# Will this change to a Trainium2 kernel pass its check?

The kernel runs 3 model parts in a row (bertl, olmo1, exaone) on the 8 cores of one Trainium2 chip. It is written with Tile and Bass and kept as a source tree under src/, which a build step joins into one file. The check builds it, runs it in the instruction-level simulator with the race detector on, and compares the outputs with a reference. The source before the change passes.

## The change

~~~diff
--- a/src/bertl/close.py
+++ b/src/bertl/close.py
@@ -1,7 +1,7 @@
 from src.bertl.config import A, B, EPS
 from src.common import rows
-from src.common.base import ALU, P
-from src.common.order import end
+from src.common.base import P
+from src.common.order import after, end
 def run(k, name, chunks):
     nc, t, g = k.nc, k.t, A if name == "A" else B
     ve, pe = k.ve[3], k.pe[3]
@@ -9,21 +9,20 @@
     z, y0, tmp = (t[f"b_{n}{name}"] for n in ("z", "y0", "st"))
     each = 8 // len(chunks)
     with k.section(f"b_close{name}") as ends:
+        rows.add_rows(k, bank, g.width, t[f"b_x1{name}"], t[f"b_bd{name}"])
         blocks = g.width // P
         for b in range(blocks):
             for r in range(8):
                 for q in range(g.parts):
                     c = q * blocks + b
                     src = t[chunks[c // each]][:].rearrange("p r (b c) -> p r b c", c=g.tok)
-                    ins = nc.tensor.matmul(bank[q * g.tok : (q + 1) * g.tok, b * P : (b + 1) * P], src[:, r, c % each, :], t["ident"][:], start=r == 0, stop=r == 7)
+                    ins = nc.tensor.matmul(bank[q * g.tok : (q + 1) * g.tok, b * P : (b + 1) * P], src[:, r, c % each, :], t["ident"][:], start=False, stop=r == 7, skip_group_check=True)
         pe.up(ins)
-        nc.vector.wait_ge(pe.sem, pe.n)
-        ve.up(nc.vector.tensor_tensor(z[:], bank[:, 0 : g.width], z[:], ALU.add))
-        nc.vector.wait_ge(ve.sem, ve.n)
-        mean, rstd = rows.stats(k, z[:], g, tmp[:], sbank, EPS)
-        rows.center(k, y0[:], z[:], mean, rstd)
-        rows.gain(k, y0[:], y0[:], t[f"b_gm{name}"][:], t[f"b_bm{name}"][:])
+        after(nc.vector, pe)
+        rowz = bank[:, 0 : g.width]
+        mean, rstd = rows.stats(k, rowz, g, tmp[:], sbank, EPS)
+        rows.apply(k, y0[:], rowz, mean, rstd, t[f"b_gm{name}"][:], t[f"b_bm{name}"][:], z[:])
         end(ends, ve, z, y0, tmp, bank, sbank, t[f"b_gm{name}"], t[f"b_bm{name}"], t["eps5"])
-        end(ends, pe, *(t[c] for c in chunks), t["ident"], t[g.mean])
+        end(ends, pe, *(t[c] for c in chunks), t["ident"], t[g.mean], t[f"b_x1{name}"], t[f"b_bd{name}"])
         end(ends, k.po[2], t["half"])
 
--- a/src/bertl/out.py
+++ b/src/bertl/out.py
@@ -1,38 +1,32 @@
 from src.bertl.config import EPS, GROUPS
 from src.common import rows
-from src.common.base import ALU
-from src.common.order import end
+from src.common.order import after, end
 BANKS = {"A": (0, 1, 2), "B": (3, 4, 5)}
 def project(k):
     nc, t, made = k.nc, k.t, k.pe[0]
     with k.section("b_project") as ends:
         for name, g in GROUPS:
+            rows.add_rows(k, k.bank[BANKS[name][0]], g.width, t[f"b_xo{name}"], t[f"b_bo{name}"])
+        for name, g in GROUPS:
             col = 0 if name == "A" else 64
             bank = k.bank[BANKS[name][0]]
             for r in range(8):
                 for q in range(g.parts):
-                    ins = nc.tensor.matmul(bank[q * g.tok : (q + 1) * g.tok, 0 : g.width], t["b_got"][:, r, col : col + g.tok], t[f"b_wo{r // 2}"][:, r % 2, q * g.width : (q + 1) * g.width], start=r == 0, stop=r == 7)
+                    ins = nc.tensor.matmul(bank[q * g.tok : (q + 1) * g.tok, 0 : g.width], t["b_got"][:, r, col : col + g.tok], t[f"b_wo{r // 2}"][:, r % 2, q * g.width : (q + 1) * g.width], start=False, stop=r == 7, skip_group_check=True)
             made.up(ins)
-            end(ends, made, bank)
-        end(ends, made, t["b_got"], *(t[f"b_wo{i}"] for i in range(4)))
+            end(ends, made, bank, t[f"b_xo{name}"], t[f"b_bo{name}"])
+        end(ends, made, t["b_got"], t["ident"], *(t[f"b_wo{i}"] for i in range(4)))
 def norm(k, name, g):
     nc, t = k.nc, k.t
     ve, pe = k.ve[3], k.pe[3]
     bank, sbank, fbank = (k.bank[i] for i in BANKS[name])
     z, x1, tmp = (t[f"b_{n}{name}"] for n in ("z", "x1", "st"))
     with k.section(f"b_norm{name}") as ends:
-        ve.up(nc.vector.tensor_tensor(z[:], t[f"b_xo{name}"][:], t[f"b_bo{name}"][:], ALU.add))
-        nc.vector.wait_ge(ve.sem, ve.n)
-        ve.up(nc.vector.tensor_tensor(z[:], bank[:, 0 : g.width], z[:], ALU.add))
-        nc.vector.wait_ge(ve.sem, ve.n)
-        mean, rstd = rows.stats(k, z[:], g, tmp[:], sbank, EPS)
-        rows.center(k, x1[:], z[:], mean, rstd)
-        rows.gain(k, x1[:], x1[:], t[f"b_ga{name}"][:], t[f"b_ba{name}"][:])
+        rowz = bank[:, 0 : g.width]
+        mean, rstd = rows.stats(k, rowz, g, tmp[:], sbank, EPS)
+        rows.apply(k, x1[:], rowz, mean, rstd, t[f"b_ga{name}"][:], t[f"b_ba{name}"][:], z[:])
         rows.flip(k, t[f"b_x1t{name}"][:], x1[:], fbank, g.width)
-        flipped = ve.n
-        ve.up(nc.vector.tensor_tensor(z[:], x1[:], t[f"b_bd{name}"][:], ALU.add))
-        end(ends, ve, t[f"b_x1t{name}"], at=flipped)
-        end(ends, ve, z, x1, tmp, bank, sbank, fbank, *(t[f"b_{n}{name}"] for n in ("xo", "bo", "ga", "ba", "bd")), t["eps5"])
+        end(ends, ve, z, x1, tmp, t[f"b_x1t{name}"], bank, sbank, fbank, t[f"b_ga{name}"], t[f"b_ba{name}"], t["eps5"])
         end(ends, pe, t["ident"], t[g.mean])
         end(ends, k.po[2], t["half"])
 
--- a/src/common/rows.py
+++ b/src/common/rows.py
@@ -1,5 +1,6 @@
 from dataclasses import dataclass
 from src.common.base import ALU
+from src.common.order import after
 @dataclass(frozen=True)
 class Group:
     tok: int
@@ -12,29 +13,31 @@
     nc, t, ve, pe, po = k.nc, k.t, k.ve[3], k.pe[3], k.po[2]
     st, mv, m, r = tmp[:, 0:6], tmp[:, 6:8], tmp[:, 8:10], tmp[:, 10:11]
     ve.up(nc.vector.bn_stats(st, z))
-    nc.vector.wait_ge(ve.sem, ve.n)
+    after(nc.vector, ve)
     ve.up(nc.vector.bn_aggr(mv, st))
-    nc.vector.wait_ge(ve.sem, ve.n)
+    after(nc.vector, ve)
     ve.up(nc.vector.scalar_tensor_tensor(mv[:, 1:2], mv[:, 0:1], mv[:, 0:1], mv[:, 1:2], ALU.mult, ALU.add))
-    nc.tensor.wait_ge(ve.sem, ve.n)
+    after(nc.tensor, ve)
     pe.up(nc.tensor.matmul(bank[:, 0:2], t[g.mean][:], mv, start=True, stop=True))
-    nc.vector.wait_ge(pe.sem, pe.n)
+    after(nc.vector, pe)
     ve.up(nc.vector.tensor_tensor(m, bank[:, 0:2], t[eps][:], ALU.add))
-    nc.vector.wait_ge(ve.sem, ve.n)
+    after(nc.vector, ve)
     ve.up(nc.vector.scalar_tensor_tensor(r, m[:, 0:1], m[:, 0:1], m[:, 1:2], ALU.mult, ALU.subtract, reverse1=True))
-    nc.gpsimd.wait_ge(ve.sem, ve.n)
+    after(nc.gpsimd, ve)
     po.up(nc.gpsimd.tensor_tensor(r, r, t["half"][:], ALU.pow))
-    nc.vector.wait_ge(po.sem, po.n)
     return m[:, 0:1], r
-def center(k, out, z, mean, rstd):
-    ve = k.ve[3]
-    ve.up(k.nc.vector.tensor_scalar(out, z, mean, rstd, ALU.subtract, ALU.mult))
-    k.nc.vector.wait_ge(ve.sem, ve.n)
-def gain(k, out, z, g, b):
-    ve = k.ve[3]
-    ve.up(k.nc.vector.tensor_tensor(out, z, g, ALU.mult))
-    k.nc.vector.wait_ge(ve.sem, ve.n)
-    ve.up(k.nc.vector.tensor_tensor(out, out, b, ALU.add))
+def apply(k, out, z, mean, rstd, gain, bias, scratch):
+    nc, ve = k.nc, k.ve[3]
+    ve.up(nc.vector.scalar_tensor_tensor(scratch, z, mean, gain, ALU.subtract, ALU.mult))
+    after(nc.vector, ve)
+    after(nc.vector, k.po[2])
+    if bias is None:
+        ve.up(nc.vector.tensor_scalar(out, scratch, rstd, None, ALU.mult))
+    else:
+        ve.up(nc.vector.scalar_tensor_tensor(out, scratch, rstd, bias, ALU.mult, ALU.add))
+def add_rows(k, bank, width, *tensors):
+    for i, x in enumerate(tensors):
+        k.nc.tensor.matmul(bank[:, 0:width], k.t["ident"][:], x[:], start=i == 0, stop=False, skip_group_check=True)
 def flip(k, out, src, bank, width):
     nc, t, ve, pe = k.nc, k.t, k.ve[3], k.pe[3]
     n = width // 128
--- a/src/olmo1/enter.py
+++ b/src/olmo1/enter.py
@@ -1,5 +1,6 @@
 from src.common import rows
-from src.common.order import end
+from src.common.base import ALU
+from src.common.order import after, end
 from src.olmo1.config import ENTRY, EPS
 def run(k):
     nc, t = k.nc, k.t
@@ -7,7 +8,8 @@
     y, n0 = t["b_y0A"], t["o_n0"]
     with k.section("o_enter") as ends:
         mean, rstd = rows.stats(k, y[:], ENTRY, t["o_st0"][:], k.bank[2], EPS)
-        rows.center(k, n0[:], y[:], mean, rstd)
+        after(nc.vector, k.po[2])
+        ve.up(nc.vector.tensor_scalar(n0[:], y[:], mean, rstd, ALU.subtract, ALU.mult))
         rows.flip(k, t["o_nt"][:], n0[:], k.bank[5], 512)
         end(ends, ve, y, n0, t["o_nt"], t["o_st0"], k.bank[2], k.bank[5], t["eps6"])
         end(ends, pe, t["ident"], t["mean2"])
--- a/src/olmo1/ffn.py
+++ b/src/olmo1/ffn.py
@@ -1,32 +1,40 @@
 from src.common.base import ACT, ALU, P
-from src.common.order import end
+from src.common.order import after, end
 def gate_up(k, name, lo, hi):
     nc, t = k.nc, k.t
-    gated, upped = k.pe[0], k.pe[1]
+    made = {"g": k.pe[0], "u": k.pe[1]}
     acted, done = k.ac[0], k.ve[0]
     hg, hid, sg = t[f"o_hg{name}"], t["o_hid"], t["o_sg"]
     with k.section(f"o_up{name}{lo}") as ends:
-        for i, j in enumerate(range(lo, hi)):
-            pair = k.bank[2 * (j % 2)], k.bank[2 * (j % 2) + 1]
-            for bank, n, count, free in ((pair[0], "g", gated, acted), (pair[1], "u", upped, done)):
-                if i >= 2:
-                    nc.tensor.wait_ge(free.sem, i - 1)
-                for kt in range(16):
-                    q, b = divmod(kt, 4)
-                    at = b * P + q * 32
-                    ins = nc.tensor.matmul(bank[:, 0:256], t[f"o_w{n}{kt // 2}"][:, kt % 2, j * P : (j + 1) * P], hg[:, :, at : at + 32], start=kt == 0, stop=kt == 15)
-                count.up(ins)
-            nc.scalar.wait_ge(gated.sem, i + 1)
-            if i >= 2:
-                nc.scalar.wait_ge(done.sem, i - 1)
-            acted.up(nc.scalar.activation(sg[:, j % 2, :], pair[0][:, 0:256], ACT.Silu))
-            nc.vector.wait_ge(upped.sem, i + 1)
-            nc.vector.wait_ge(acted.sem, i + 1)
-            done.up(nc.vector.tensor_tensor(hid[:, j, :], pair[1][:, 0:256], sg[:, j % 2, :], ALU.mult))
-        end(ends, upped, hg, *(t[f"o_w{n}{i}"] for n in "gu" for i in range(8)))
-        used = {j % 2 for j in range(lo, hi)}
-        end(ends, acted, *(k.bank[2 * u] for u in used))
-        end(ends, done, hid, sg, *(k.bank[2 * u + 1] for u in used))
+        used = set()
+        for u in range(lo, hi):
+            j, n = u // 2, "gu"[u % 2]
+            bank, free = k.bank[u % 4], (acted, done)[u % 2]
+            if u - 4 >= lo:
+                nc.tensor.wait_ge(free.sem, free.n - 1)
+            for kt in range(16):
+                q, b = divmod(kt, 4)
+                at = b * P + q * 32
+                ins = nc.tensor.matmul(bank[:, 0:256], t[f"o_w{n}{kt // 2}"][:, kt % 2, j * P : (j + 1) * P], hg[:, :, at : at + 32], start=kt == 0, stop=kt == 15)
+            made[n].up(ins)
+            used.add((n, u % 4))
+            if n == "g":
+                after(nc.scalar, made["g"])
+                if u - 3 >= lo:
+                    nc.scalar.wait_ge(done.sem, done.n - 1)
+                acted.up(nc.scalar.activation(sg[:, j % 2, :], bank[:, 0:256], ACT.Silu))
+            else:
+                after(nc.vector, made["u"])
+                if u > lo:
+                    after(nc.vector, acted)
+                done.up(nc.vector.tensor_tensor(hid[:, j, :], bank[:, 0:256], sg[:, j % 2, :], ALU.mult))
+        last = made["gu"[(hi - 1) % 2]]
+        end(ends, last, hg)
+        for n in {n for n, _ in used}:
+            end(ends, made[n], *(t[f"o_w{n}{i}"] for i in range(8)))
+            end(ends, acted if n == "g" else done, sg, *(k.bank[b] for m, b in used if m == n))
+        if done.n:
+            end(ends, done, hid)
 def down(k, name, lo, hi):
     nc, t = k.nc, k.t
     made, by_ve, by_ac = k.pe[2], k.ve[1], k.ac[1]
@@ -49,6 +57,7 @@
                 by_ac.up(nc.scalar.copy(to[:, :, c % 8, :], src))
         end(ends, made, hid, *(t[f"o_wd{j}"] for j in range(8)))
         n = min(hi - lo, 4)
-        end(ends, by_ve, out, *(k.bank[i] for i in range(1, n, 2)))
+        if n > 1:
+            end(ends, by_ve, out, *(k.bank[i] for i in range(1, n, 2)))
         end(ends, by_ac, out, *(k.bank[i] for i in range(0, n, 2)))
 
--- a/src/olmo1/out.py
+++ b/src/olmo1/out.py
@@ -1,33 +1,34 @@
 from src.common import rows
-from src.common.base import ALU
-from src.common.order import end
+from src.common.order import after, end
 from src.olmo1.config import EPS, G
 BANKS = {"A": (0, 1, 2), "B": (3, 4, 7)}
 def project(k):
     nc, t, made = k.nc, k.t, k.pe[0]
     with k.section("o_project") as ends:
+        for name in "AB":
+            rows.add_rows(k, k.bank[BANKS[name][0]], 512, t[f"o_yd{name}"])
         for name, col in (("A", 0), ("B", 32)):
             bank = k.bank[BANKS[name][0]]
             for i in range(16):
                 h, r = divmod(i, 8)
                 for q in range(4):
-                    ins = nc.tensor.matmul(bank[q * 32 : q * 32 + 32, :], t[f"o_got{h}"][:, r, col : col + 32], t[f"o_wo{2 * r + h}"][:, q * 512 : q * 512 + 512], start=i == 0, stop=i == 15)
+                    ins = nc.tensor.matmul(bank[q * 32 : q * 32 + 32, :], t[f"o_got{h}"][:, r, col : col + 32], t[f"o_wo{2 * r + h}"][:, q * 512 : q * 512 + 512], start=False, stop=i == 15, skip_group_check=True)
             made.up(ins)
-            end(ends, made, bank)
-        end(ends, made, t["o_got0"], t["o_got1"], *(t[f"o_wo{i}"] for i in range(16)))
+            end(ends, made, bank, t[f"o_yd{name}"])
+        end(ends, made, t["o_got0"], t["o_got1"], t["ident"], *(t[f"o_wo{i}"] for i in range(16)))
 def norm(k, name):
     nc, t = k.nc, k.t
-    ve, pe = k.ve[3], k.pe[3]
+    ve, pe, kept = k.ve[3], k.pe[3], k.ac[3]
     bank, sbank, fbank = (k.bank[i] for i in BANKS[name])
     x1, h2, tmp = (t[f"o_{n}{name}"] for n in ("x1", "h2", "st"))
     with k.section(f"o_norm{name}") as ends:
-        ve.up(nc.vector.tensor_tensor(x1[:], bank[:], t[f"o_yd{name}"][:], ALU.add))
-        nc.vector.wait_ge(ve.sem, ve.n)
-        mean, rstd = rows.stats(k, x1[:], G, tmp[:], sbank, EPS)
-        rows.center(k, h2[:], x1[:], mean, rstd)
-        ve.up(nc.vector.tensor_tensor(h2[:], h2[:], t["o_gm"][:], ALU.mult))
+        mean, rstd = rows.stats(k, bank[:], G, tmp[:], sbank, EPS)
+        rows.apply(k, h2[:], bank[:], mean, rstd, t["o_gm"][:], None, t["o_u"][:])
+        after(nc.scalar, ve)
+        kept.up(nc.scalar.copy(x1[:], bank[:]))
         rows.flip(k, t[f"o_ht{name}"][:], h2[:], fbank, 512)
-        end(ends, ve, x1, h2, tmp, t[f"o_ht{name}"], bank, sbank, fbank, t[f"o_yd{name}"], t["o_gm"], t["eps6"])
+        end(ends, ve, h2, tmp, t[f"o_ht{name}"], sbank, fbank, t["o_u"], t["o_gm"], t["eps6"])
+        end(ends, kept, x1, bank)
         end(ends, pe, t["ident"], t["mean4"])
         end(ends, k.po[2], t["half"])
 
--- a/src/olmo1/plan.py
+++ b/src/olmo1/plan.py
@@ -22,6 +22,7 @@
     rows += [(f"o_wu{i}", (67 + 4 * i) * KB, (P, 2, 1024), BF, "o_qkv", "o_upB") for i in range(8)]
     rows += [(f"o_wd{j}", (99 + 4 * j) * KB, (P, 2048), BF, "o_ffnA", "o_downB") for j in range(8)]
     rows += [("o_gm", 175 * KB, (P, 512), BF, "o_attend", "o_out"), ("o_hid", 131 * KB, (P, 8, 256), BF, "o_ffnA", "o_downB")]
+    rows += [("o_u", 195 * KB, (P, 512), F32, "o_out", "o_out")]
     rows += [("o_sg", 163 * KB, (P, 2, 256), BF, "o_ffnA", "o_upB")]
     for i, n in enumerate("AB"):
         rows += [
--- a/src/schedule.py
+++ b/src/schedule.py
@@ -28,8 +28,8 @@
     b_loads.second(k)
     o_loads.projections(k)
     b_flip.run(k)
+    b_attend.run(k)
     o_tables.run(k)
-    b_attend.run(k)
     with meeting(k, [t["b_got"]]) as m:
         scatter(m, 0, t["b_got"][:], t["b_mix"][:])
     o_fold.run(k, "q")
@@ -107,51 +107,51 @@
 def group_b(k):
     t = k.t
     e_loads.small(k)
-    o_ffn.gate_up(k, "B", 0, 1)
+    o_ffn.gate_up(k, "B", 0, 2)
     o_close.run(k, "A")
     with meeting(k, [t["e_xg"]], "e") as m:
         e_qkv.enter(k)
         gather(m, 0, t["e_xg"][:], t["e_xs"][:])
-    o_ffn.gate_up(k, "B", 1, 3)
+    o_ffn.gate_up(k, "B", 2, 5)
     e_qkv.run(k)
-    o_ffn.gate_up(k, "B", 3, 4)
+    o_ffn.gate_up(k, "B", 5, 8)
     e_attend.turn(k)
-    o_ffn.gate_up(k, "B", 4, 5)
+    o_ffn.gate_up(k, "B", 8, 9)
     e_attend.scores(k)
     e_loads.tiles(k, "e_wg", "exaone_w_gate")
-    o_ffn.gate_up(k, "B", 5, 6)
+    o_ffn.gate_up(k, "B", 9, 12)
     e_attend.flip(k)
-    o_ffn.gate_up(k, "B", 6, 7)
     e_attend.mix(k)
     e_loads.tiles(k, "e_wu", "exaone_w_up")
-    o_ffn.gate_up(k, "B", 7, 8)
-    e_loads.tiles(k, "e_wd", "exaone_w_down")
+    o_ffn.gate_up(k, "B", 12, 13)
     with meeting(k, [t["e_parts0"]], "e") as m:
         e_out.partial(k, "a", "e_wo", 2, "e_mT")
         gather(m, 0, t["e_parts0"][:], t["e_part"][:])
+    o_ffn.gate_up(k, "B", 13, 16)
+    send_rows(k, "A")
+    e_loads.tiles(k, "e_wd", "exaone_w_down")
+    store_rows(k, "A")
+    e_out.total(k, "a", "e_parts0")
+    o_ffn.down(k, "B", 0, 2)
+    e_out.add_norm(k, "a", 16)
     with meeting(k, [t["o_yg0"]]) as m:
-        o_ffn.down(k, "B", 0, 4)
-        o_ffn.down(k, "B", 4, 8)
+        o_ffn.down(k, "B", 2, 6)
+        e_ffn.run(k)
+        o_ffn.down(k, "B", 6, 8)
         scatter(m, 0, t["o_yg0"][:], t["o_yp0"][:])
-    e_out.total(k, "a", "e_parts0")
-    o_ffn.down(k, "B", 8, 10)
-    e_out.add_norm(k, "a", 16)
-    o_ffn.down(k, "B", 10, 12)
-    e_ffn.run(k)
-    o_ffn.down(k, "B", 12, 14)
     with meeting(k, [t["e_parts1"]], "e") as m:
         e_out.partial(k, "m", "e_wd", 4, "e_hid")
         gather(m, 0, t["e_parts1"][:], t["e_part"][:])
     with meeting(k, [t["o_yg1"]]) as m:
+        o_ffn.down(k, "B", 8, 13)
+        e_out.total(k, "m", "e_parts1")
+        o_ffn.down(k, "B", 13, 14)
+        e_out.add_norm(k, "m", 32)
         o_ffn.down(k, "B", 14, 16)
         scatter(m, 0, t["o_yg1"][:], t["o_yp1"][:])
-    send_rows(k, "A")
-    e_out.total(k, "m", "e_parts1")
-    e_out.add_norm(k, "m", 32)
+    e_close.run(k)
+    k.stores.put(k.outs[2][:, :], t["e_row"][:].rearrange("i h p c -> i (h p c)"))
     o_close.run(k, "B")
     send_rows(k, "B")
-    e_close.run(k)
-    store_rows(k, "A")
-    k.stores.put(k.outs[2][:, :], t["e_row"][:].rearrange("i h p c -> i (h p c)"))
     store_rows(k, "B")
 
~~~

## Review

The diff adds a tile o_u at 195 KB in src/olmo1/plan.py, live in phase o_out only, and imports after from src/common/order.py. This look asks which tiles in src/ are placed from 180 KB up, and over which phases, so that their bytes can be compared with those of o_u.

~~~text
$ grep -rnE '(1[89][0-9]|20[0-9]|19[0-9]) ?\* ?KB|\(1[89][0-9] \+|o_out\"|def after|def end' src
src/olmo1/plan.py:9:    rows += [("vecs", 181 * KB, (48, P), BF, "start", "b_flip"), ("cols", 205 * KB + 512, (P, 48), F32, "b_flip", "end")]
src/olmo1/plan.py:10:    rows += [("o_cst", 193 * KB, (P, 2, 512), BF, "b_flip", "o_qkv")]
src/olmo1/plan.py:13:    rows += [("o_rope", 183 * KB, (P, 4, 512), BF, "o_qkv", "o_qkv")]
src/olmo1/plan.py:14:    rows += [(f"o_{n}{h}", (187 + 2 * h + i) * KB, (P, 512), BF, "o_qkv", "o_attend") for h in range(2) for i, n in enumerate("qk")]
src/olmo1/plan.py:15:    rows += [("o_v", 191 * KB, (P, 4, 256), BF, "o_qkv", "o_attend")]
src/olmo1/plan.py:16:    rows += [("o_p", 183 * KB, (P, 4, 512), BF, "o_attend", "o_attend"), ("o_pT", 195 * KB, (P, 3, 512), BF, "o_attend", "o_attend")]
src/olmo1/plan.py:17:    rows += [(f"o_mix{h}", (198 + h) * KB, (P, 8, 64), BF, "o_attend", "o_out") for h in range(2)]
src/olmo1/plan.py:18:    rows += [(f"o_got{h}", (200 + h) * KB, (P, 8, 64), BF, "o_attend", "o_out") for h in range(2)]
src/olmo1/plan.py:19:    rows += [("o_sm", 205 * KB + 704, (P, 4, 4), F32, "o_attend", "o_attend"), ("o_st0", 205 * KB + 768, (P, 12), F32, "b_close", "o_enter")]
src/olmo1/plan.py:20:    rows += [(f"o_wo{i}", (99 + 4 * i) * KB, (P, 2048), BF, wo_life(i), "o_out") for i in range(16)]
src/olmo1/plan.py:24:    rows += [("o_gm", 175 * KB, (P, 512), BF, "o_attend", "o_out"), ("o_hid", 131 * KB, (P, 8, 256), BF, "o_ffnA", "o_downB")]
src/olmo1/plan.py:28:            (f"o_yd{n}", (202 + i) * KB, (P, 512), BF, "o_enter", "o_out"),
src/olmo1/plan.py:29:            (f"o_x1{n}", (167 + 2 * i) * KB, (P, 512), F32, "o_out", "o_close" + n),
src/olmo1/plan.py:30:            (f"o_h2{n}", (171 + i) * KB, (P, 512), BF, "o_out", "o_out"),
src/olmo1/plan.py:31:            (f"o_ht{n}", (173 + i) * KB, (P, 512), BF, "o_out", "o_ffnA"),
src/olmo1/plan.py:32:            (f"o_hg{n}", (176 + 8 * i) * KB, (P, 8, 512), BF, "o_out", "o_ffnA" if n == "A" else "o_upB"),
src/olmo1/plan.py:33:            (f"o_st{n}", 205 * KB + 832 + 64 * i, (P, 12), F32, "o_out", "o_out"),
src/bertl/plan.py:15:        rows += [(f"b_{n}A", (183 + i) * KB, (P, 512), BF, "start", "b_close"), (f"b_{n}B", 189 * KB + 512 * i, (P, 256), BF, "start", "b_close")]
src/bertl/plan.py:16:    rows += [(f"b_b{n}", 192 * KB + 32 * i, (P, 4 if n == "up" else 1), F32, "start", "b_down") for i, n in enumerate(("q", "k", "up"))]
src/bertl/plan.py:17:    rows += [("b_bv", 192 * KB + 256, (P, P), BF, "start", "b_attend")]
src/bertl/plan.py:18:    rows += [("b_mix", 199 * KB + 512, (P, 8, 96), BF, "b_attend", "b_out"), ("b_got", 201 * KB, (P, 8, 96), BF, "b_attend", "b_out")]
src/bertl/plan.py:31:            (f"b_y0{n}", 204 * KB + (0 if a else 1024), (P, g.width), BF, "b_close", "o_out"),
src/schedule.py:12:LIFE = ["start", "b_flip", "b_qkv", "b_attend", "b_out", "b_up", "b_down", "b_close", "o_enter", "e_keys", "o_qkv", "o_attend", "o_out"]
src/common/arena.py:3:SIZE = 206 * KB
src/common/order.py:28:def end(ends, count, *tensors, at=None):
src/common/order.py:30:def after(engine, count):
src/exaone/plan.py:7:    rows += [("e_w", 151 * KB, (P, 16, 384), BF, "o_ffnA", "e_qkv"), ("e_wo", 192 * KB, (P, 2, 2048), BF, "o_ffnA", "e_out")]
src/exaone/plan.py:12:    rows += [("e_q", 180 * KB, (16, 5, 64), F32, "e_qkv", "e_qkv"), ("e_sq", 181 * KB + 256, (16, 5, 64), F32, "e_qkv", "e_qkv")]
src/exaone/plan.py:13:    rows += [("e_qd", 182 * KB + 512, (16, 5, 2, 64), BF, "e_qkv", "e_attend"), ("e_rs", 166 * KB + 512, (16, 8), F32, "e_qkv", "e_qkv")]
src/exaone/plan.py:14:    rows += [("e_vn", 166 * KB + 544, (16, 64), BF, "e_qkv", "e_mix"), ("e_qT", 205 * KB, (P, 5, 16), BF, "e_attend", "e_attend")]
src/exaone/plan.py:15:    rows += [("e_qb", 200 * KB, (P, 16, 16, 4), BF, "e_attend", "e_attend"), ("e_p", 202 * KB, (64, 2, 4, P), BF, "e_attend", "e_flip")]
src/exaone/plan.py:16:    rows += [("e_pT", 204 * KB, (P, 8, 64), BF, "e_flip", "e_mix"), ("e_sm", 166 * KB + 672, (64, 8), F32, "e_attend", "e_attend")]
src/exaone/plan.py:21:    rows += [("e_t", 175 * KB, (P, 256), F32, "e_out", "e_close"), ("e_ss", 205 * KB + 160, (P, 2, 16), F32, "e_out", "e_close")]
src/exaone/plan.py:22:    rows += [("e_parts0", 176 * KB, (P, 8, 256), BF, "e_out", "e_norm"), ("e_parts1", 180 * KB, (P, 8, 256), BF, "e_ffn", "e_close")]
~~~

The printed lines put o_pT at 195 KB in o_attend, 3 KB long, e_wo from 192 KB starting in o_ffnA, and o_u 2 KB long in o_out; how phases are opened is not shown. This look asks how src/schedule.py orders the phases and calls around the diff's hunks.

~~~text
$ cat -n src/schedule.py | sed -n '1,80p'
1	from src.bertl import attend as b_attend, close as b_close, ffn as b_ffn, flip as b_flip, loads as b_loads, out as b_out
2	from src.bertl import plan as b_plan
3	from src.bertl.config import GROUPS
4	from src.common import consts
5	from src.common.base import BF
6	from src.common.exchange import gather, meeting, scatter
7	from src.common.first import Stores, to_first
8	from src.exaone import attend as e_attend, close as e_close, ffn as e_ffn, keys as e_keys, loads as e_loads, out as e_out
9	from src.exaone import plan as e_plan, qkv as e_qkv
10	from src.olmo1 import attend as o_attend, close as o_close, enter as o_enter, ffn as o_ffn, fold as o_fold, loads as o_loads, out as o_out
11	from src.olmo1 import plan as o_plan, qkv as o_qkv, tables as o_tables
12	LIFE = ["start", "b_flip", "b_qkv", "b_attend", "b_out", "b_up", "b_down", "b_close", "o_enter", "e_keys", "o_qkv", "o_attend", "o_out"]
13	LIFE += ["o_ffnA", "o_closeA", "e_qkv", "e_attend", "e_flip", "e_mix", "o_upB", "e_out", "e_norm", "e_ffn", "o_downB", "o_closeB", "e_close", "end"]
14	def place(k, arena):
15	    for table in (consts.table("start", "end"), b_plan.table(), o_plan.table(), e_plan.table()):
16	        arena.place(table, LIFE)
17	def run(k):
18	    k.stores = Stores(k)
19	    bertl(k)
20	    olmo1(k)
21	    group_b(k)
22	def bertl(k):
23	    t = k.t
24	    b_loads.first(k)
25	    consts.make(k.nc, t)
26	    b_loads.vectors(k)
27	    o_loads.first(k)
28	    b_loads.second(k)
29	    o_loads.projections(k)
30	    b_flip.run(k)
31	    o_tables.run(k)
32	    b_attend.run(k)
33	    with meeting(k, [t["b_got"]]) as m:
34	        scatter(m, 0, t["b_got"][:], t["b_mix"][:])
35	    o_fold.run(k, "q")
36	    b_out.project(k)
37	    with meeting(k, [t["b_xgA"], t["b_xgB"]]) as m:
38	        for i, (n, g) in enumerate(GROUPS):
39	            b_out.norm(k, n, g)
40	            gather(m, i, t[f"b_xg{n}"][:], t[f"b_x1t{n}"][:])
41	    o_fold.run(k, "k")
42	    o_fold.run(k, "v")
43	    o_loads.output(k, 0, 8, gate=k.pe[0])
44	    e_loads.past(k, "k")
45	    b_ffn.up(k, "A")
46	    with meeting(k, [t[f"b_yg{i}"] for i in range(3)]) as m:
47	        for i in range(2):
48	            b_ffn.down(k, "A", 4 * i, 4 * i + 4, t[f"b_yp{i}"])
49	            scatter(m, i, t[f"b_yg{i}"][:], t[f"b_yp{i}"][:])
50	        b_ffn.up(k, "B")
51	        b_ffn.down(k, "B", 0, 8, t["b_yp2"])
52	        scatter(m, 2, t["b_yg2"][:], t["b_yp2"][:])
53	    o_loads.hidden(k, "g", gate=k.pe[3])
54	    b_close.run(k, "A", ["b_yg0", "b_yg1"])
55	    with meeting(k, [t["o_ng"]]) as m:
56	        o_enter.run(k)
57	        gather(m, 0, t["o_ng"][:], t["o_nt"][:])
58	    b_close.run(k, "B", ["b_yg2"])
59	    o_enter.residual(k)
60	    e_keys.run(k)
61	def olmo1(k):
62	    t = k.t
63	    o_loads.output(k, 8, 16, gate=k.pe[0])
64	    o_loads.hidden(k, "u")
65	    o_qkv.run(k)
66	    y0 = {n: k.nc.dram_tensor(f"y0{n}", [8, 128, g.width], BF) for n, g in GROUPS}
67	    with meeting(k, list(y0.values()), "first0") as m:
68	        for i, n in enumerate("AB"):
69	            to_first(k, m, i, y0[n][:, :, :], lambda r: [(y0[n][r, :, :], t[f"b_y0{n}"][:])])
70	    o_loads.gain(k)
71	    o_attend.run(k)
72	    with meeting(k, [t["o_got0"], t["o_got1"]]) as m:
73	        for h in range(2):
74	            scatter(m, h, t[f"o_got{h}"][:], t[f"o_mix{h}"][:])
75	    o_out.project(k)
76	    with meeting(k, [t["o_hgA"], t["o_hgB"]]) as m:
77	        for i, n in enumerate("AB"):
78	            o_out.norm(k, n)
79	            gather(m, i, t[f"o_hg{n}"][:], t[f"o_ht{n}"][:])
80	    o_loads.down(k, gate=k.pe[0])
~~~

The printed lines put o_u, o_pT and e_wo on shared bytes in different phases, while the meaning of their phases is not shown yet. This look asks how the helpers end and after in src/common/order.py, which the diff imports, register an order or issue a wait.

~~~text
$ cat -n src/common/order.py | sed -n '1,60p'
1	from contextlib import contextmanager
2	class Count:
3	    def __init__(self, tc, name):
4	        self.sem, self.n, self.past = tc.alloc_semaphore(name), 0, 0
5	    def up(self, ins, by=1):
6	        ins.then_inc(self.sem, by)
7	        self.n += by
8	        return self.n
9	class Kit:
10	    def __init__(self, tc, ins, outs):
11	        self.tc, self.nc, self.ins, self.outs = tc, tc.nc, ins, outs
12	        for name, n in (("pe", 4), ("ac", 4), ("ve", 5), ("po", 3)):
13	            setattr(self, name, [Count(tc, f"{name}{i}") for i in range(n)])
14	        self.counts = [*self.pe, *self.ac, *self.ve, *self.po]
15	        self.t = {}
16	    @contextmanager
17	    def section(self, name):
18	        for c in self.counts:
19	            c.past, c.n = c.past + c.n, 0
20	        ends, done = [], {}
21	        with self.tc.tile_critical(name=name, done=done):
22	            yield ends
23	            for c in self.counts:
24	                if c.n:
25	                    done[c.sem, c.n] = []
26	            for c, n, tensors in ends:
27	                done.setdefault((c.sem, n), []).extend(x[:] for x in tensors)
28	def end(ends, count, *tensors, at=None):
29	    ends.append((count, count.n if at is None else at, tensors))
30	def after(engine, count):
31	    engine.wait_ge(count.sem, count.n)
~~~

src/common/order.py resets every Count to zero at each section and hands (semaphore, n) pairs to tile_critical; o_u is live in o_out, the phase before o_ffnA. The new gate_up counts half-steps u, two for each j. This look asks which range group A passes to gate_up from line 80 on.

~~~text
$ cat -n src/schedule.py | sed -n '80,158p'
80	    o_loads.down(k, gate=k.pe[0])
81	    e_loads.attention(k)
82	    e_loads.past(k, "v")
83	    o_ffn.gate_up(k, "A", 0, 8)
84	    for n, g in GROUPS:
85	        store_y0(k, g, 256 if n == "A" else 0, t[f"b_y0{n}"], y0[n])
86	    with meeting(k, [t["o_yg0"], t["o_yg1"]]) as m:
87	        for c in range(2):
88	            o_ffn.down(k, "A", 8 * c, 8 * c + 8)
89	            scatter(m, c, t[f"o_yg{c}"][:], t[f"o_yp{c}"][:])
90	def store_y0(k, g, at, own, others):
91	    for q in range(g.parts):
92	        part, col = slice(q * g.tok, (q + 1) * g.tok), slice(q * g.width, (q + 1) * g.width)
93	        k.stores.put(k.outs[0][at : at + g.tok, col], own[part, :])
94	        rest = k.outs[0][at + g.tok : at + 8 * g.tok, col].rearrange("(r i) c -> r i c", i=g.tok)
95	        k.stores.put(rest, others[1:8, part, :])
96	def send_rows(k, n):
97	    t = k.t
98	    with meeting(k, [t[f"o_all{n}"]], "first" + n) as m:
99	        to_first(k, m, 0, t[f"o_all{n}"][:], lambda r: [(t[f"o_all{n}"][:, r, :], t[f"o_y1{n}"][:])])
100	def store_rows(k, n):
101	    t = k.t
102	    for q in range(4):
103	        part = slice(32 * q, 32 * q + 32)
104	        dst = k.outs[1][:, q * 512 : q * 512 + 512].rearrange("(r n i) c -> n i r c", n=2, i=32)["AB".index(n)]
105	        k.stores.put(dst[:, 0, :], t[f"o_y1{n}"][part, :])
106	        k.stores.put(dst[:, 1:8, :], t[f"o_all{n}"][part, 1:8, :])
107	def group_b(k):
108	    t = k.t
109	    e_loads.small(k)
110	    o_ffn.gate_up(k, "B", 0, 1)
111	    o_close.run(k, "A")
112	    with meeting(k, [t["e_xg"]], "e") as m:
113	        e_qkv.enter(k)
114	        gather(m, 0, t["e_xg"][:], t["e_xs"][:])
115	    o_ffn.gate_up(k, "B", 1, 3)
116	    e_qkv.run(k)
117	    o_ffn.gate_up(k, "B", 3, 4)
118	    e_attend.turn(k)
119	    o_ffn.gate_up(k, "B", 4, 5)
120	    e_attend.scores(k)
121	    e_loads.tiles(k, "e_wg", "exaone_w_gate")
122	    o_ffn.gate_up(k, "B", 5, 6)
123	    e_attend.flip(k)
124	    o_ffn.gate_up(k, "B", 6, 7)
125	    e_attend.mix(k)
126	    e_loads.tiles(k, "e_wu", "exaone_w_up")
127	    o_ffn.gate_up(k, "B", 7, 8)
128	    e_loads.tiles(k, "e_wd", "exaone_w_down")
129	    with meeting(k, [t["e_parts0"]], "e") as m:
130	        e_out.partial(k, "a", "e_wo", 2, "e_mT")
131	        gather(m, 0, t["e_parts0"][:], t["e_part"][:])
132	    with meeting(k, [t["o_yg0"]]) as m:
133	        o_ffn.down(k, "B", 0, 4)
134	        o_ffn.down(k, "B", 4, 8)
135	        scatter(m, 0, t["o_yg0"][:], t["o_yp0"][:])
136	    e_out.total(k, "a", "e_parts0")
137	    o_ffn.down(k, "B", 8, 10)
138	    e_out.add_norm(k, "a", 16)
139	    o_ffn.down(k, "B", 10, 12)
140	    e_ffn.run(k)
141	    o_ffn.down(k, "B", 12, 14)
142	    with meeting(k, [t["e_parts1"]], "e") as m:
143	        e_out.partial(k, "m", "e_wd", 4, "e_hid")
144	        gather(m, 0, t["e_parts1"][:], t["e_part"][:])
145	    with meeting(k, [t["o_yg1"]]) as m:
146	        o_ffn.down(k, "B", 14, 16)
147	        scatter(m, 0, t["o_yg1"][:], t["o_yp1"][:])
148	    send_rows(k, "A")
149	    e_out.total(k, "m", "e_parts1")
150	    e_out.add_norm(k, "m", 32)
151	    o_close.run(k, "B")
152	    send_rows(k, "B")
153	    e_close.run(k)
154	    store_rows(k, "A")
155	    k.stores.put(k.outs[2][:, :], t["e_row"][:].rearrange("i h p c -> i (h p c)"))
156	    store_rows(k, "B")
~~~

Line 83 passes 0 to 8 to gate_up for group A and the diff leaves it, so under half-steps j runs 0 to 3 only; line 88 then runs down for A. This look asks what down reads of o_hid, which the diff shows only in part.

~~~text
$ cat -n src/olmo1/ffn.py | sed -n '1,56p'
1	from src.common.base import ACT, ALU, P
2	from src.common.order import end
3	def gate_up(k, name, lo, hi):
4	    nc, t = k.nc, k.t
5	    gated, upped = k.pe[0], k.pe[1]
6	    acted, done = k.ac[0], k.ve[0]
7	    hg, hid, sg = t[f"o_hg{name}"], t["o_hid"], t["o_sg"]
8	    with k.section(f"o_up{name}{lo}") as ends:
9	        for i, j in enumerate(range(lo, hi)):
10	            pair = k.bank[2 * (j % 2)], k.bank[2 * (j % 2) + 1]
11	            for bank, n, count, free in ((pair[0], "g", gated, acted), (pair[1], "u", upped, done)):
12	                if i >= 2:
13	                    nc.tensor.wait_ge(free.sem, i - 1)
14	                for kt in range(16):
15	                    q, b = divmod(kt, 4)
16	                    at = b * P + q * 32
17	                    ins = nc.tensor.matmul(bank[:, 0:256], t[f"o_w{n}{kt // 2}"][:, kt % 2, j * P : (j + 1) * P], hg[:, :, at : at + 32], start=kt == 0, stop=kt == 15)
18	                count.up(ins)
19	            nc.scalar.wait_ge(gated.sem, i + 1)
20	            if i >= 2:
21	                nc.scalar.wait_ge(done.sem, i - 1)
22	            acted.up(nc.scalar.activation(sg[:, j % 2, :], pair[0][:, 0:256], ACT.Silu))
23	            nc.vector.wait_ge(upped.sem, i + 1)
24	            nc.vector.wait_ge(acted.sem, i + 1)
25	            done.up(nc.vector.tensor_tensor(hid[:, j, :], pair[1][:, 0:256], sg[:, j % 2, :], ALU.mult))
26	        end(ends, upped, hg, *(t[f"o_w{n}{i}"] for n in "gu" for i in range(8)))
27	        used = {j % 2 for j in range(lo, hi)}
28	        end(ends, acted, *(k.bank[2 * u] for u in used))
29	        end(ends, done, hid, sg, *(k.bank[2 * u + 1] for u in used))
30	def down(k, name, lo, hi):
31	    nc, t = k.nc, k.t
32	    made, by_ve, by_ac = k.pe[2], k.ve[1], k.ac[1]
33	    hid, out = t["o_hid"], t[f"o_yp{lo // 8}"]
34	    to = out[:].rearrange("p s (b c) -> p s b c", c=32)
35	    with k.section(f"o_down{name}{lo}") as ends:
36	        for i, c in enumerate(range(lo, hi)):
37	            bank = k.bank[i % 4]
38	            if i >= 4:
39	                nc.tensor.wait_ge(*((by_ve if i % 2 else by_ac).sem, (i - 4) // 2 + 1))
40	            for j in range(8):
41	                ins = nc.tensor.matmul(bank[:, 0:256], t[f"o_wd{j}"][:, c * P : (c + 1) * P], hid[:, j, :], start=j == 0, stop=j == 7)
42	            made.up(ins)
43	            src = bank[:, 0:256].rearrange("p (s c) -> p s c", s=8)
44	            if i % 2:
45	                nc.vector.wait_ge(made.sem, i + 1)
46	                by_ve.up(nc.vector.tensor_copy(to[:, :, c % 8, :], src))
47	            else:
48	                nc.scalar.wait_ge(made.sem, i + 1)
49	                by_ac.up(nc.scalar.copy(to[:, :, c % 8, :], src))
50	        end(ends, made, hid, *(t[f"o_wd{j}"] for j in range(8)))
51	        n = min(hi - lo, 4)
52	        end(ends, by_ve, out, *(k.bank[i] for i in range(1, n, 2)))
53	        end(ends, by_ac, out, *(k.bank[i] for i in range(0, n, 2)))
~~~

Line 83 leaves the group A call at 0 to 8 although gate_up now counts halves, so the columns j 4 to 7 of o_hid look unwritten for A. This look asks where src/olmo1/plan.py places o_hid, o_wo and o_wd, and which tiles held the bytes of o_hid before.

~~~text
$ cat -n src/olmo1/plan.py | sed -n '1,50p'
1	from src.common.arena import KB
2	from src.common.base import BF, F32, P
3	def wo_life(i):
4	    return "b_qkv" if i < 3 else "b_out" if i < 12 else "b_up"
5	def table():
6	    rows = [(f"o_raw{n}", at * KB, (P, 16, 256), BF, "start", "b_up") for n, at in zip("qkv", (19, 27, 85))]
7	    rows += [("o_wf", 163 * KB, (P, 8, 768), BF, "b_out", "o_qkv"), ("o_fold", 175 * KB, (P, 4, 256), F32, "b_out", "b_up")]
8	    rows += [(f"o_cs{i}", (179 + i) * KB, (P, 4, P), BF, "start", "b_flip") for i in range(2)]
9	    rows += [("vecs", 181 * KB, (48, P), BF, "start", "b_flip"), ("cols", 205 * KB + 512, (P, 48), F32, "b_flip", "end")]
10	    rows += [("o_cst", 193 * KB, (P, 2, 512), BF, "b_flip", "o_qkv")]
11	    rows += [("o_n0", 96 * KB, (P, 512), BF, "b_close", "o_enter"), ("o_nt", 97 * KB, (P, 512), BF, "b_close", "o_enter")]
12	    rows += [("o_ng", 175 * KB, (P, 8, 512), BF, "o_enter", "o_qkv")]
13	    rows += [("o_rope", 183 * KB, (P, 4, 512), BF, "o_qkv", "o_qkv")]
14	    rows += [(f"o_{n}{h}", (187 + 2 * h + i) * KB, (P, 512), BF, "o_qkv", "o_attend") for h in range(2) for i, n in enumerate("qk")]
15	    rows += [("o_v", 191 * KB, (P, 4, 256), BF, "o_qkv", "o_attend")]
16	    rows += [("o_p", 183 * KB, (P, 4, 512), BF, "o_attend", "o_attend"), ("o_pT", 195 * KB, (P, 3, 512), BF, "o_attend", "o_attend")]
17	    rows += [(f"o_mix{h}", (198 + h) * KB, (P, 8, 64), BF, "o_attend", "o_out") for h in range(2)]
18	    rows += [(f"o_got{h}", (200 + h) * KB, (P, 8, 64), BF, "o_attend", "o_out") for h in range(2)]
19	    rows += [("o_sm", 205 * KB + 704, (P, 4, 4), F32, "o_attend", "o_attend"), ("o_st0", 205 * KB + 768, (P, 12), F32, "b_close", "o_enter")]
20	    rows += [(f"o_wo{i}", (99 + 4 * i) * KB, (P, 2048), BF, wo_life(i), "o_out") for i in range(16)]
21	    rows += [(f"o_wg{i}", (35 + 4 * i) * KB, (P, 2, 1024), BF, "b_close", "o_upB") for i in range(8)]
22	    rows += [(f"o_wu{i}", (67 + 4 * i) * KB, (P, 2, 1024), BF, "o_qkv", "o_upB") for i in range(8)]
23	    rows += [(f"o_wd{j}", (99 + 4 * j) * KB, (P, 2048), BF, "o_ffnA", "o_downB") for j in range(8)]
24	    rows += [("o_gm", 175 * KB, (P, 512), BF, "o_attend", "o_out"), ("o_hid", 131 * KB, (P, 8, 256), BF, "o_ffnA", "o_downB")]
25	    rows += [("o_sg", 163 * KB, (P, 2, 256), BF, "o_ffnA", "o_upB")]
26	    for i, n in enumerate("AB"):
27	        rows += [
28	            (f"o_yd{n}", (202 + i) * KB, (P, 512), BF, "o_enter", "o_out"),
29	            (f"o_x1{n}", (167 + 2 * i) * KB, (P, 512), F32, "o_out", "o_close" + n),
30	            (f"o_h2{n}", (171 + i) * KB, (P, 512), BF, "o_out", "o_out"),
31	            (f"o_ht{n}", (173 + i) * KB, (P, 512), BF, "o_out", "o_ffnA"),
32	            (f"o_hg{n}", (176 + 8 * i) * KB, (P, 8, 512), BF, "o_out", "o_ffnA" if n == "A" else "o_upB"),
33	            (f"o_st{n}", 205 * KB + 832 + 64 * i, (P, 12), F32, "o_out", "o_out"),
34	            (f"o_all{n}", (51 + 8 * i) * KB, (P, 8, 512), BF, "e_out", "end"),
35	            (f"o_y1{n}", (164 + i) * KB, (P, 512), BF, "o_close" + n, "end"),
36	        ]
37	    for i in range(2):
38	        rows += [(f"o_yp{i}", (135 + 4 * i) * KB, (P, 8, 256), BF, "o_ffnA", "o_closeB"), (f"o_yg{i}", (143 + 4 * i) * KB, (P, 8, 256), BF, "o_ffnA", "o_closeB")]
39	    return rows
~~~

The printed lines place o_hid at 131 KB from o_ffnA to o_downB, and line 83 fills it only in part. This look asks where lib/concourse decides that a read of SBUF meets memory that is unwritten or belongs to another tensor, and what it reports.

~~~text
$ grep -rnE 'uninit|unwritten|never written|not written|stale|poison|UNINIT' lib/concourse
(library or docs, not printed)
~~~

ffn.py line 41 reads hid[:, j, :] for j 0 to 7; plan.py puts o_hid over the bytes of o_wo8 at 131 KB; timeline_sim.py line 176 has a switch for an uninitialized-read check. The new order also runs e_out.partial before the last gate_up, against LIFE. Which e_out tiles share bytes with tiles live to o_upB?

~~~text
$ cat -n src/exaone/plan.py | sed -n '1,50p'
1	from src.common.arena import KB
2	from src.common.base import BF, F32, P
3	def table():
4	    rows = [(f"e_kp{i}", (19 + 4 * i) * KB, (P, 4, 8, 64), BF, "b_down", "e_keys") for i in range(4)]
5	    rows += [(f"e_kT{i}", (3 + 4 * i) * KB, (P, 4, 512), BF, "e_keys", "e_attend") for i in range(4)]
6	    rows += [(f"e_vp{i}", (19 + 4 * i) * KB, (P, 4, 8, 64), BF, "o_qkv", "e_mix") for i in range(4)]
7	    rows += [("e_w", 151 * KB, (P, 16, 384), BF, "o_ffnA", "e_qkv"), ("e_wo", 192 * KB, (P, 2, 2048), BF, "o_ffnA", "e_out")]
8	    rows += [("e_wg", 3 * KB, (P, 16, 512), BF, "e_flip", "e_ffn"), ("e_wu", 19 * KB, (P, 16, 512), BF, "o_upB", "e_ffn")]
9	    rows += [("e_wd", 35 * KB, (P, 4, 2048), BF, "e_out", "e_close"), ("e_row", 67 * KB, (16, 2, P, 8), BF, "e_close", "e_close")]
10	    rows += [("e_xs", 166 * KB, (P, 256), BF, "o_closeA", "e_qkv"), ("e_xg", 176 * KB, (P, 8, 256), BF, "o_closeA", "e_qkv")]
11	    rows += [("e_gqk", 171 * KB, (16, 5, 64), BF, "o_closeA", "e_qkv"), ("e_cs", 171 * KB + 640, (16, 2, 32), BF, "o_closeA", "e_qkv")]
12	    rows += [("e_q", 180 * KB, (16, 5, 64), F32, "e_qkv", "e_qkv"), ("e_sq", 181 * KB + 256, (16, 5, 64), F32, "e_qkv", "e_qkv")]
13	    rows += [("e_qd", 182 * KB + 512, (16, 5, 2, 64), BF, "e_qkv", "e_attend"), ("e_rs", 166 * KB + 512, (16, 8), F32, "e_qkv", "e_qkv")]
14	    rows += [("e_vn", 166 * KB + 544, (16, 64), BF, "e_qkv", "e_mix"), ("e_qT", 205 * KB, (P, 5, 16), BF, "e_attend", "e_attend")]
15	    rows += [("e_qb", 200 * KB, (P, 16, 16, 4), BF, "e_attend", "e_attend"), ("e_p", 202 * KB, (64, 2, 4, P), BF, "e_attend", "e_flip")]
16	    rows += [("e_pT", 204 * KB, (P, 8, 64), BF, "e_flip", "e_mix"), ("e_sm", 166 * KB + 672, (64, 8), F32, "e_attend", "e_attend")]
17	    rows += [("e_pnm", 166 * KB + 704, (64, 16), BF, "e_attend", "e_flip"), ("e_pn", 166 * KB + 736, (16, 64), BF, "e_flip", "e_mix")]
18	    rows += [("e_mT", 166 * KB + 864, (P, 2, 16), BF, "e_mix", "e_out")]
19	    rows += [("e_x1", 172 * KB, (P, 256), F32, "e_qkv", "e_close"), ("e_x1h", 173 * KB, (P, 256), BF, "e_norm", "e_close")]
20	    rows += [("e_part", 173 * KB + 512, (P, 256), BF, "e_out", "e_close"), ("e_sq2", 174 * KB, (P, 256), F32, "e_out", "e_close")]
21	    rows += [("e_t", 175 * KB, (P, 256), F32, "e_out", "e_close"), ("e_ss", 205 * KB + 160, (P, 2, 16), F32, "e_out", "e_close")]
22	    rows += [("e_parts0", 176 * KB, (P, 8, 256), BF, "e_out", "e_norm"), ("e_parts1", 180 * KB, (P, 8, 256), BF, "e_ffn", "e_close")]
23	    rows += [("e_sg", 171 * KB + 768, (P, 4, 16), BF, "e_ffn", "e_ffn"), ("e_hid", 171 * KB + 896, (P, 4, 16), BF, "e_ffn", "e_ffn")]
24	    return rows
~~~

The plans give each tile an address and a first and last phase; o_hid reuses the bytes of o_wo8, and e_out is now called before the end of o_upB. This look asks how src/common/arena.py turns addresses and phases into tiles.

~~~text
$ cat -n src/common/arena.py | sed -n '1,60p'
1	from src.common.base import BF, F32, P
2	KB = 1024
3	SIZE = 206 * KB
4	class Arena:
5	    def __init__(self, k, stack):
6	        self.k, nc = k, k.nc
7	        stack.enter_context(nc.sbuf_tensor("arena", [P, SIZE // 4], F32))
8	        self.base, self.placed = nc.sbuf_base - SIZE, []
9	        k.bank = [nc.alloc_psum_tensor(f"bank{i}", [P, 512], F32) for i in range(8)]
10	    def place(self, table, life):
11	        for name, at, shape, dtype, first, last in table:
12	            size = (2 if dtype == BF else 4) * _product(shape[1:])
13	            a, b = life.index(first), life.index(last)
14	            assert at % 32 == 0 and at + size <= SIZE and a <= b, name
15	            for other, lo, hi, c, d in self.placed:
16	                assert at >= hi or at + size <= lo or a > d or b < c, f"{name} meets {other}"
17	            self.placed.append((name, at, at + size, a, b))
18	            self.k.t[name] = self.k.nc.alloc_sbuf_tensor_at(name, list(shape), dtype, offset=self.base + at)
19	def _product(shape):
20	    n = 1
21	    for s in shape:
22	        n *= s
23	    return n
~~~

The grep for uninitialized reads pointed to lib/concourse/timeline_sim.py line 176, a switch for that check. This look asks where the switch and the errors for reads of reused or unwritten memory are used.

~~~text
$ grep -rnE 'check_uninitialized_reads|[Uu]ninitiali[sz]ed read|mark_uninit|invalidat.*(tile|memory|alloc)|released.*(tile|bytes|memory).*read|read.*(released|another tensor|reused)' lib/concourse
(library or docs, not printed)
~~~

arena.py line 16 asserts that tiles sharing bytes have disjoint LIFE ranges, and bass_interp_rust.pyi lines 453 to 462 say that, with the check left on as by default, a read of unwritten bytes or another tensor's raises. Still open: b_x1 is now read in b_close, and b_attend precedes o_tables. Until when does b_x1 live, and do b_attend tiles lie over o_cs or vecs?

~~~text
$ cat -n src/bertl/plan.py | sed -n '1,45p'
1	from src.bertl.config import GROUPS, ROWS
2	from src.common.arena import KB
3	from src.common.base import BF, F32, P
4	def table():
5	    rows = [(f"b_x{i}", (99 + 2 * i) * KB, (P, 1024), BF, "start", "b_flip") for i in range(6)]
6	    rows += [(f"b_xt{b}", (111 + 6 * b) * KB, (P, 8, 384), BF, "b_flip", "b_attend") for b in range(2)]
7	    rows += [(f"b_w{n}", (123 + 2 * i) * KB, (P, 8, P), BF, "start", "b_attend") for i, n in enumerate("qkv")]
8	    for b in range(2):
9	        rows += [(f"b_{n}t{b}", 129 * KB + 768 * (2 * i + b), (P, 384), BF, "b_qkv", "b_attend") for i, n in enumerate("qk")]
10	        rows += [(f"b_v{b}", 132 * KB + 768 * b, (P, 3, P), BF, "b_qkv", "b_attend")]
11	        rows += [(f"b_pT{b}", 136 * KB + 512 + 4608 * b, (P, 2, 3, 384), BF, "b_attend", "b_attend")]
12	    rows += [("b_p", 133 * KB + 512, (P, 4, 384), BF, "b_attend", "b_attend"), ("b_sm", 145 * KB + 512, (P, 4, 4), F32, "b_attend", "b_attend")]
13	    rows += [(f"b_wo{i}", (147 + 4 * i) * KB, (P, 2, 1024), BF, "start", "b_out") for i in range(4)]
14	    for i, (n, _) in enumerate(ROWS):
15	        rows += [(f"b_{n}A", (183 + i) * KB, (P, 512), BF, "start", "b_close"), (f"b_{n}B", 189 * KB + 512 * i, (P, 256), BF, "start", "b_close")]
16	    rows += [(f"b_b{n}", 192 * KB + 32 * i, (P, 4 if n == "up" else 1), F32, "start", "b_down") for i, n in enumerate(("q", "k", "up"))]
17	    rows += [("b_bv", 192 * KB + 256, (P, P), BF, "start", "b_attend")]
18	    rows += [("b_mix", 199 * KB + 512, (P, 8, 96), BF, "b_attend", "b_out"), ("b_got", 201 * KB, (P, 8, 96), BF, "b_attend", "b_out")]
19	    rows += [("b_wup", 35 * KB, (P, 8, 512), BF, "start", "b_down"), ("b_wdn", 43 * KB, (P, 4, 1024), BF, "start", "b_down")]
20	    for n, g in GROUPS:
21	        a = n == "A"
22	        size = g.width * 2
23	        rows += [
24	            (f"b_z{n}", (195 if a else 197) * KB, (P, g.width), F32, "b_out", "b_close"),
25	            (f"b_xo{n}", (198 if a else 199) * KB, (P, g.width), BF, "start", "b_out"),
26	            (f"b_xg{n}", (51 if a else 59) * KB, (P, 8, g.width), BF, "b_out", "b_down"),
27	            (f"b_hid{n}", (63 if a else 67) * KB, (P, 4, 8 * g.tok), BF, "b_up", "b_down"),
28	            (f"b_x1{n}", 93 * KB + (0 if a else 1024), (P, g.width), BF, "b_out", "b_close"),
29	            (f"b_x1t{n}", 94 * KB + (512 if a else 1536), (P, g.width), BF, "b_out", "b_up"),
30	            (f"b_st{n}", 98 * KB + (0 if a else 64), (P, 12), F32, "b_out", "b_close"),
31	            (f"b_y0{n}", 204 * KB + (0 if a else 1024), (P, g.width), BF, "b_close", "o_out"),
32	        ]
33	    rows += [(f"b_yp{i}", (69 + 4 * i) * KB, (P, 8, 256), BF, "b_down", "b_close") for i in range(3)]
34	    rows += [(f"b_yg{i}", (81 + 4 * i) * KB, (P, 8, 256), BF, "b_down", "b_close") for i in range(3)]
35	    return rows
~~~

arena.py allocates every tile statically, so b_attend called before o_tables can write over what o_tables reads only where addresses meet. This look asks which tiles src/bertl/attend.py names, next to those named in src/olmo1/tables.py.

~~~text
$ grep -rnE 'o_cs|"o_cst"|"vecs"|t\["b_(mix|p|pT|q|k|v|s)[A-Za-z0-9]*"\]|"o_hid"|o_wo\{|o_hid' src
src/olmo1/tables.py:6:    cst = t["o_cst"]
src/olmo1/tables.py:11:                ins = nc.tensor.transpose(bank[:, (4 * i + b) * P : (4 * i + b + 1) * P], t[f"o_cs{i}"][:, b, :], t["ident"][:])
src/olmo1/tables.py:13:        pe.up(nc.tensor.transpose(other[:, 0:48], t["vecs"][:], t["ident"][0:48, 0:48]))
src/olmo1/tables.py:20:        end(ends, pe, t["o_cs0"], t["o_cs1"], t["vecs"], t["ident"])
src/olmo1/plan.py:8:    rows += [(f"o_cs{i}", (179 + i) * KB, (P, 4, P), BF, "start", "b_flip") for i in range(2)]
src/olmo1/plan.py:9:    rows += [("vecs", 181 * KB, (48, P), BF, "start", "b_flip"), ("cols", 205 * KB + 512, (P, 48), F32, "b_flip", "end")]
src/olmo1/plan.py:10:    rows += [("o_cst", 193 * KB, (P, 2, 512), BF, "b_flip", "o_qkv")]
src/olmo1/plan.py:20:    rows += [(f"o_wo{i}", (99 + 4 * i) * KB, (P, 2048), BF, wo_life(i), "o_out") for i in range(16)]
src/olmo1/plan.py:24:    rows += [("o_gm", 175 * KB, (P, 512), BF, "o_attend", "o_out"), ("o_hid", 131 * KB, (P, 8, 256), BF, "o_ffnA", "o_downB")]
src/olmo1/ffn.py:7:    hg, hid, sg = t[f"o_hg{name}"], t["o_hid"], t["o_sg"]
src/olmo1/ffn.py:33:    hid, out = t["o_hid"], t[f"o_yp{lo // 8}"]
src/olmo1/loads.py:8:        k.stream.feed("o_cs", [(t[f"o_cs{i}"], [(t[f"o_cs{i}"][:, :, h * 64 : h * 64 + 64], src) for h in range(2)])])
src/olmo1/loads.py:9:    vecs = [(t["vecs"][16 * i : 16 * i + 16, :], I[n][:].rearrange("(k p) -> k p", p=P)) for i, n in enumerate(("olmo1_g_a", "exaone_g_a2", "exaone_g_m2"))]
src/olmo1/loads.py:10:    k.stream.feed("vecs", [(t["vecs"], vecs)])
src/olmo1/loads.py:15:    k.stream.feed(f"o_wo{lo}", [(k.t[f"o_wo{i}"], [(k.t[f"o_wo{i}"][:], wo[i * P : (i + 1) * P, :])]) for i in range(lo, hi)], gate=gate)
src/olmo1/qkv.py:10:    ng, wf, cst = t["o_ng"], t["o_wf"], t["o_cst"]
src/olmo1/out.py:14:                    ins = nc.tensor.matmul(bank[q * 32 : q * 32 + 32, :], t[f"o_got{h}"][:, r, col : col + 32], t[f"o_wo{2 * r + h}"][:, q * 512 : q * 512 + 512], start=i == 0, stop=i == 15)
src/olmo1/out.py:17:        end(ends, made, t["o_got0"], t["o_got1"], *(t[f"o_wo{i}"] for i in range(16)))
src/bertl/attend.py:23:    sm = t["b_sm"]
src/bertl/attend.py:46:                ins = nc.tensor.transpose(bank[:, j * P : (j + 1) * P], t["b_p"][:, u % 4, j * P : (j + 1) * P], t["ident"][:])
src/bertl/attend.py:85:            p, r = t["b_p"][:, u % 4, :], sm[:, u % 4, 2:3]
src/bertl/attend.py:124:            exped.up(nc.scalar.activation(t["b_p"][:, u % 4, :], sbank[u % 3][:, 0:384], ACT.Exp, bias=sm[:, u % 4, 0:1], scale=1.0, accum_out=sm[:, u % 4, 1:2]))
src/bertl/attend.py:136:                out_ac.up(nc.scalar.copy(t["b_mix"][:, s0:s1, c0:c1], mbank[b][:, lo:hi].rearrange("p (s c) -> p s c", s=s1 - s0)))
src/bertl/attend.py:151:        end(ends, mixed, *(t[f"b_{n}{b}"] for n in ("qt", "kt", "v", "pT") for b in range(2)), t["ident"], t["b_p"])
src/bertl/attend.py:152:        end(ends, out_ac, t["b_mix"], t["b_bk"], *k.bank)
src/bertl/attend.py:155:        end(ends, scaled, t["b_p"], t["b_sm"])
src/schedule.py:34:        scatter(m, 0, t["b_got"][:], t["b_mix"][:])
~~~

The last result showed o_tables reading o_cs (179 KB) and vecs (181 KB), away from the b_attend tiles, and line 28 of src/bertl/plan.py, printed before, has b_x1 living to b_close, so those two are closed. The group A call at line 83 still fires. The question now is whether the check reports a bad read on o_hid.

## Verdict

1. The change makes gate_up count half-steps: u runs from lo to hi, j = u // 2. The group B calls are rescaled to cover 0 to 16; schedule.py line 83 still passes 0, 8 for group A.
2. Before, ffn.py line 9 took j from 0 to 7, and line 25 wrote all eight hid[:, j, :].
3. Now A stops at u = 7, so j is 0 to 3. schedule.py line 88 calls down for A, and ffn.py line 41 reads hid[:, 0 to 7, :].
4. plan.py line 24 puts o_hid at 131 KB. o_wo8 lies at 99 + 4 * 8 = 131 KB (line 20), live to o_out, so hid columns 4 to 7 still hold o_wo8 bytes.
5. bass_interp_rust.pyi lines 453 to 462: the check is on by default and raises for unwritten bytes or another tensor's.
6. Closed: o_u (195 to 197 KB, o_out) against o_pT, which ends in o_attend, and b_zA, which ends in b_close; b_x1 lives to b_close (bertl/plan.py line 28); b_attend tiles miss o_cs and vecs; o_allA (51 KB) and e_wd (35 KB) are first used after the last gate_up of B.
7. Open: Tile's entry waits, meetings and load gates were not read; a build-time cycle there is likely absent. The group A read weighs most: bad read.

Forecast: bad read.

## The check

~~~text
tile_stack_bertl_olmo1_exaone.py: 38 modules, 1486 lines
E   concourse.bass_interp.WorkerFailure: Worker process crashed during simulation: 1 (exit code 1), 2 (exit code 1), 3 (exit code 1), 4 (exit code 1), 5 (exit code 1), 6 (exit code 1), 7 (exit code 1), 8 (exit code 1)
E   Worker 1 raised RuntimeError: Attempt to read data for sbuf tensor timed_kernel/o_hid_240 (id: 153) accessed memory that's potentially conflicting with
E     - timed_kernel/o_wo8_207 (debug: Some(OpDebugInfo(OpDebugInfoData { op_name: None, tensorizer_id: None, filename: Some("tile_stack_bertl_olmo1_exaone.py"), lineno: Some(32), bass_funcname: Some("common_arena__Arena.place"), kernel_name: Some("test_tile_stack_bertl_olmo1_exaone:timed_kernel"), 
E    [len(self.mem_ids) = 220]
E   caused by RuntimeError: in instruction I-2838: OpDebugInfo(OpDebugInfoData { op_name: None, tensorizer_id: None, filename: Some("tile_stack_bertl_olmo1_exaone.py"), lineno: Some(1085), bass_funcname: Some("olmo1_ffn__down"), kernel_name: Some("test_tile_stack_bertl_olmo1_exaone:timed_kernel"), 
E   (The other workers' errors are in this exception's `raised`, and on stderr.)
1 failed
~~~

## Finding the cause

The check answered that the read of o_hid in down, at instruction I-2838, met bytes of o_wo8, so the bad read fired as traced. This look asks which ranges every call of gate_up in src/ now passes, so that each can be compared with the half-step count.

~~~text
$ grep -rnE 'gate_up\(' src
src/olmo1/ffn.py:3:def gate_up(k, name, lo, hi):
src/schedule.py:83:    o_ffn.gate_up(k, "A", 0, 8)
src/schedule.py:110:    o_ffn.gate_up(k, "B", 0, 2)
src/schedule.py:115:    o_ffn.gate_up(k, "B", 2, 5)
src/schedule.py:117:    o_ffn.gate_up(k, "B", 5, 8)
src/schedule.py:119:    o_ffn.gate_up(k, "B", 8, 9)
src/schedule.py:122:    o_ffn.gate_up(k, "B", 9, 12)
src/schedule.py:126:    o_ffn.gate_up(k, "B", 12, 13)
src/schedule.py:130:    o_ffn.gate_up(k, "B", 13, 16)
~~~

The list shows nine lines: the definition, line 83 and seven group B calls; the group B calls join from 0 to 16 without a gap, and line 83, the only group A call, still passes 0, 8. Does the check pass once group A covers all sixteen half-steps?

The message names a read of o_hid that met bytes of o_wo8, in down of src/olmo1/ffn.py. The change made gate_up count half-steps: u runs from lo to hi and j is u // 2, so hid gets one column block j for every two steps. The group B calls in src/schedule.py were rescaled and run from 0 to 16, but line 83 still passes 0, 8 for group A. Those eight half-steps write hid for j 0 to 3. The down call of line 88 then reads hid for j 0 to 7. For j 4 to 7 it finds the bytes that o_wo8, placed at 99 + 4 * 8 = 131 KB like o_hid, left there. The new count of half-steps in gate_up, with line 83 left as it was, set it off.

~~~diff
--- a/src/schedule.py
+++ b/src/schedule.py
@@ -80,7 +80,7 @@
     o_loads.down(k, gate=k.pe[0])
     e_loads.attention(k)
     e_loads.past(k, "v")
-    o_ffn.gate_up(k, "A", 0, 8)
+    o_ffn.gate_up(k, "A", 0, 16)
     for n, g in GROUPS:
         store_y0(k, g, 256 if n == "A" else 0, t[f"b_y0{n}"], y0[n])
     with meeting(k, [t["o_yg0"], t["o_yg1"]]) as m:
~~~

With group A running half-steps 0 to 15, hid is written for j 0 to 7 before down reads it, so the conflict with o_wo8 should disappear. The check likely passes; the reordered meetings of group B remain the part that has been read least.

~~~text
tile_stack_bertl_olmo1_exaone.py: 38 modules, 1486 lines
Relative error of output 0 in the simulator: 3.488e-03
Relative error of output 1 in the simulator: 6.120e-03
Relative error of output 2 in the simulator: 9.058e-03
1 passed
~~~

## Why

The change makes gate_up in src/olmo1/ffn.py count half-steps, with j = u // 2, and the group B calls in src/schedule.py now run from 0 to 16. Line 83 kept 0, 8 for group A, so only j 0 to 3 of o_hid were written before the down call of line 88, which reads j 0 to 7. At 131 KB, o_hid takes the bytes of o_wo8, and the failing run names that tile for the read in down. With line 83 alone changed to 0, 16 the check passed, which bears this cause out.

In these runs the read of o_hid in down failed where the gate_up call for group A left half of the eight column blocks unwritten, and held where it covered all eight.

Read before the verdict: src/schedule.py:1-80, src/common/order.py:1-60, src/schedule.py:80-158, src/olmo1/ffn.py:1-56, src/olmo1/plan.py:1-50, src/exaone/plan.py:1-50, src/common/arena.py:1-60, src/bertl/plan.py:1-45.
